# Will this change to a Trainium2 kernel pass its check?

The kernel runs 3 model parts in a row (beit, qwen317, starcoder3) on the 8 cores of one Trainium2 chip. It is written with Tile and Bass and kept as a source tree under src/, which a build step joins into one file. The check builds it, runs it in the instruction-level simulator with the race detector on, and compares the outputs with a reference. The source before the change passes.

## The change

~~~diff
--- a/src/beit/ln1.py
+++ b/src/beit/ln1.py
@@ -6,7 +6,7 @@
 SEMS = ("l_z", "l_st", "l_hn", "l_tr", "l_ev", "l_qk", "l_v", "l_qe", "l_ve")
 def dve(k):
     nc, s = k.nc.vector, k.sem
-    x, h, bn, mv, rs = k.sb("b_x"), k.sb("b_h"), k.sb("b_bn"), k.sb("b_mv"), k.sb("b_rs")
+    x, bn, mv = k.sb("b_x"), k.sb("b_bn"), k.sb("b_mv")
     for i in range(TILES + 4):
         if i < TILES:
             stream.landed(k, nc, load.X[i])
@@ -14,14 +14,11 @@
                 nc.bn_stats(out=bn[:, i, c, :], in_=x[:, i, c * 512 : (c + 1) * 512]).then_inc(s["l_st"], 1)
             nc.wait_ge(s["l_st"], 2 * i + 2)
             nc.bn_aggr(out=mv[:, i, :], in_=bn[:, i, :, :]).then_inc(s["stat"], 1)
-        if 1 <= i <= TILES:
-            n = i - 1
-            nc.wait_ge(s["root"], ROOT_LN1 + n + 1)
-            nc.reciprocal(rs[:, n : n + 1], rs[:, n : n + 1]).then_inc(s["flip"], 1)
-            nc.wait_ge(s["flip"], ROOT_LN1 + n + 1)
-            nc.tensor_scalar(h[:, n, :], x[:, n, :], mv[:, n, 0:1], rs[:, n : n + 1], SUB, MUL).then_inc(s["l_hn"], 1)
         if i == 0:
             fold.first_dve(k)
+            normalize(k, 0)
+        if 2 <= i <= TILES:
+            normalize(k, i - 1)
         if i == 3:
             fold.bias_dve(k)
         if i == 4:
@@ -35,6 +32,12 @@
             if n == 0:
                 nc.wait_ge(s["w_d"], 5)
             nc.tensor_tensor(k.sb("b_v")[:, n, :], k.bank(6 + n % 2)[:, 0:128], k.sb("b_bvb")[:], ADD).then_inc(s["l_ve"], 1)
+def normalize(k, n):
+    nc, s, rs = k.nc.vector, k.sem, k.sb("b_rs")[:, n : n + 1]
+    nc.wait_ge(s["root"], ROOT_LN1 + n + 1)
+    nc.reciprocal(rs, rs).then_inc(s["flip"], 1)
+    nc.wait_ge(s["flip"], ROOT_LN1 + n + 1)
+    nc.tensor_scalar(k.sb("b_h")[:, n, :], k.sb("b_x")[:, n, :], k.sb("b_mv")[:, n, 0:1], rs, SUB, MUL).then_inc(s["l_hn"], 1)
 def zeros_dve(k):
     for head in range(2):
         other = slice(64 - head * 64, 128 - head * 64)
@@ -45,7 +48,7 @@
         if i < TILES:
             nc.wait_ge(s["stat"], STAT_LN1 + i + 1)
             nc.activation(k.sb("b_rs")[:, i : i + 1], k.sb("b_mv")[:, i, 1:2], ACT.Sqrt, bias=k.sb("eps6")[:]).then_inc(s["root"], 1)
-        if i == 1:
+        if i == 0:
             fold.scale_act(k)
         if 2 <= i <= TILES + 1:
             n = i - 2
--- a/src/beit/tail.py
+++ b/src/beit/tail.py
@@ -11,6 +11,8 @@
     nc.wait_ge(s[f"d_in{min(a, EARLY)}"], LAND[a] if a < EARLY else LAND[TILES - 1])
     if a == 2:
         nc.wait_ge(s["d_ea"], TILES)
+    if a > 2:
+        nc.wait_ge(s["t_a"], a)
     for j in range(FT):
         mm = nc.matmul(bank(k, a)[:, j * 16 : (j + 1) * 16], k.sb("b_recv")[:, a, j * 128 : (j + 1) * 128], k.sb("pick")[:, 0:16], start=True, stop=True)
     mm.then_inc(s["t_p"], 1)
@@ -32,13 +34,14 @@
 def square_pe(k, a):
     nc, s = k.nc.tensor, k.sem
     nc.wait_ge(s["t_a"], a + 1)
+    nc.wait_ge(s["d_ea" if a else "d_ed"], 3)
     for j in range(FT):
-        mm = nc.matmul(k.bank(6 + a)[0:16, 0:1], k.sb("b_ysq")[:, a, j * 16 : (j + 1) * 16], k.sb("ones")[:, 0:1], start=j == 0, stop=j == FT - 1)
+        mm = nc.matmul(k.bank(4 + a)[0:16, 0:1], k.sb("b_ysq")[:, a, j * 16 : (j + 1) * 16], k.sb("ones")[:, 0:1], start=j == 0, stop=j == FT - 1)
     mm.then_inc(s["t_p"], 1)
 def square_out(k, a):
     nc, s = k.nc.scalar, k.sem
     nc.wait_ge(s["t_p"], a + 3)
-    nc.activation(k.sb("q_ss")[:, a : a + 1], k.bank(6 + a)[0:16, 0:1], ACT.Copy).then_inc(s["t_a"], 1)
+    nc.activation(k.sb("q_ss")[:, a : a + 1], k.bank(4 + a)[0:16, 0:1], ACT.Copy).then_inc(s["t_a"], 1)
 def gain_dve(k, a):
     nc, s = k.nc.vector, k.sem
     nc.wait_ge(s["t_d"], 2 * a + 2)
@@ -55,14 +58,14 @@
 def rows_pe(k, a):
     nc, s = k.nc.tensor, k.sem
     nc.wait_ge(s["t_d"], 2 * a + 2)
-    nc.wait_ge(s["t_a"], min(a, 1) + 3)
+    nc.wait_ge(s["q_un"], 2)
     if a >= 2:
         nc.wait_ge(s["t_a"], a + 3)
-    nc.transpose(k.bank_bf(6 + a % 2)[:, 0:128], k.sb("b_y0T")[:, a, :], k.sb("ident")[:]).then_inc(s["t_p"], 1)
+    nc.transpose(k.bank_bf(a % 2)[:, 0:128], k.sb("b_y0T")[:, a, :], k.sb("ident")[:]).then_inc(s["t_p"], 1)
 def rows_act(k, a):
     nc, s = k.nc.scalar, k.sem
     nc.wait_ge(s["t_p"], a + 8)
-    nc.activation(k.sb("b_y0")[:, a, :], k.bank_bf(6 + a % 2)[:, 0:128], ACT.Copy).then_inc(s["t_a"], 1)
+    nc.activation(k.sb("b_y0")[:, a, :], k.bank_bf(a % 2)[:, 0:128], ACT.Copy).then_inc(s["t_a"], 1)
 def rows_pool(k, a):
     k.nc.gpsimd.wait_ge(k.sem["t_a"], a + 5)
     out = k.y0_all[ORDER[a] * 128 : ORDER[a] * 128 + 128, :]
--- a/src/main.py
+++ b/src/main.py
@@ -45,7 +45,7 @@
         k.y1_all = nc.dram_tensor("y1_all", [256, 2048], BF)
         k.y2_all = nc.dram_tensor("y2_all", [256, 3072], BF)
         k.sem = sems.take(tc, LOCAL, REMOTE)
-        used = [n for n in plan.tensors if n not in second.FIRST_USED]
+        used = [n for n in plan.tensors if n not in (*second.FIRST_USED, *third.FIRST_USED)]
         end1, end2, end3 = (k.sem[f"end{n}"] for n in (1, 2, 3))
         with tc.tile_critical(name="attention", done={(end1, 1): k.memory(used), (end1, 2): [k.y0_all[:, :]]}):
             first.sp(k)
@@ -53,20 +53,19 @@
             first.act(k)
             first.dve(k)
             first.pool(k)
-        nc.sync.dma_start(out=outs[0][:, :], in_=k.y0_all[:, :])
-        with tc.tile_critical(name="hidden", done={(end2, 1): k.memory(second.USED), (end2, 2): [k.y1_all[:, :], k.y2_all[:, :]]}):
+        with tc.tile_critical(name="hidden", done={(end2, 1): k.memory(second.USED), (end2, 2): [k.y1_all[:, :]]}):
             second.sp(k)
             second.pe(k)
             second.act(k)
             second.dve(k)
             second.pool(k)
         nc.sync.dma_start(out=outs[1][:, :], in_=k.y1_all[:, :])
-        nc.sync.dma_start(out=outs[2][0:128, :], in_=k.y2_all[0:128, :])
+        nc.sync.dma_start(out=outs[0][:, :], in_=k.y0_all[:, :])
         with tc.tile_critical(name="last", done={(end3, 1): [*k.memory(third.USED), k.y2_all[:, :]]}):
             third.sp(k)
             third.pe(k)
             third.act(k)
             third.dve(k)
             third.pool(k)
-        nc.sync.dma_start(out=outs[2][128:256, :], in_=k.y2_all[128:256, :])
+        nc.sync.dma_start(out=outs[2][:, :], in_=k.y2_all[:, :])
 
--- a/src/qwen/load.py
+++ b/src/qwen/load.py
@@ -7,7 +7,7 @@
 END = WDOWN + 6
 SEMS = ("q_small_in",)
 def loads(k):
-    mixed, normed, handed = (("a_in", 80),), (("h_in3", 16),), (("y_in1", 16),)
+    mixed, normed, handed = (("a_in", 80),), (("h_in3", 16),), (("y_in1", 16), ("ss_in1", 16))
     gate_up = (mixed, mixed, normed, normed, handed, handed)
     out = []
     for name, lo, n in (("q", 0, 256), ("k", 256, 128), ("v", 384, 128)):
--- a/src/sections/first.py
+++ b/src/sections/first.py
@@ -23,20 +23,16 @@
         b_mlp.down_pe(k, a)
         if a in (2, 3):
             b_tail.reduce_pe(k, a - 2)
+        if a in (3, 4):
+            b_tail.square_pe(k, a - 3)
     q_qkv.pe(k, 0, 0, 16)
-    for a in (0, 1):
-        b_tail.square_pe(k, a)
     for a in (2, 3, 4):
         b_tail.reduce_pe(k, a)
-    for a in (0, 1):
-        b_tail.rows_pe(k, a)
     q_qkv.pe(k, 1, 0, 8)
     q_attn.turn_pe(k, 0)
     q_qkv.pe(k, 1, 8, 12)
     q_attn.scores_pe(k, 0)
     q_qkv.pe(k, 1, 12, 16)
-    for a in (2, 3, 4):
-        b_tail.rows_pe(k, a)
     q_attn.weights_pe(k, 0)
     q_attn.mix_pe(k, 0)
     q_oproj.pe(k, 0)
@@ -45,6 +41,8 @@
     q_attn.weights_pe(k, 1)
     q_attn.mix_pe(k, 1)
     q_oproj.pe(k, 1)
+    for a in range(5):
+        b_tail.rows_pe(k, a)
     for a in (0, 1):
         q_oproj.sum_pe(k, a)
         q_oproj.square_pe(k, a)
@@ -59,25 +57,23 @@
         b_mlp.down_act(k, a)
         if a in (2, 3):
             b_tail.square_act(k, a - 2)
+        if a in (3, 4):
+            b_tail.square_out(k, a - 3)
     q_qkv.order_act(k, 0)
     q_qkv.order_act(k, 1)
-    for a in (0, 1):
-        b_tail.square_out(k, a)
     q_qkv.root_act(k, 0)
     q_qkv.root_act(k, 1)
     q_qkv.empty_act(k, 0)
-    for a in (0, 1):
-        b_tail.rows_act(k, a)
     q_attn.soft_act(k, 0)
     q_qkv.empty_act(k, 1)
-    for a in (2, 3, 4):
-        b_tail.rows_act(k, a)
     q_attn.mix_act(k, 0)
     q_oproj.empty_act(k, 0)
     q_attn.soft_act(k, 1)
     q_attn.mix_act(k, 1)
     k.warm("Sqrt", 2)
     q_oproj.empty_act(k, 1)
+    for a in range(5):
+        b_tail.rows_act(k, a)
     for a in (0, 1):
         q_oproj.rows_act(k, a)
 def dve(k):
@@ -125,16 +121,14 @@
         b_mlp.down_pool(k, a)
         if a in (2, 3):
             b_tail.early_pool(k, a - 2)
-    for a in (0, 1):
-        b_tail.square_pool(k, a)
+        if a in (3, 4):
+            b_tail.square_pool(k, a - 3)
     q_qkv.value_pool(k, 0)
-    for a in (0, 1):
-        b_tail.rows_pool(k, a)
     q_qkv.value_pool(k, 1)
-    for a in (2, 3, 4):
-        b_tail.rows_pool(k, a)
     for a in (0, 1):
         q_oproj.empty_pool(k, a)
+    for a in range(5):
+        b_tail.rows_pool(k, a)
     for a in (0, 1):
         q_oproj.norm_pool(k, a)
 def sp(k):
@@ -144,7 +138,7 @@
     stream.issue(k, b_load.loads(k, k.nc.sync.partition_id()), b_load.SMALL)
     q_load.small_sp(k)
     stream.issue(k, q_load.loads(k), b_load.END)
-    for name, count in (("x_p", 4), ("root", counts.ROOT_QMLP + 2), ("x_d", 6), ("h2_in0", 16)):
+    for name, count in (("x_p", 4), ("t_a", 9), ("root", counts.ROOT_QMLP + 2), ("x_d", 6), ("h2_in0", 16)):
         k.nc.sync.wait_ge(k.sem[name], count)
     k.nc.sync.nop().then_inc(k.sem["end1"], 1)
     for name, count in (("y0_in0", 32), ("y0_in1", 48)):
--- a/src/sections/second.py
+++ b/src/sections/second.py
@@ -6,8 +6,8 @@
 from src.star import mlp as s_mlp
 from src.star import norm as s_norm
 Q, S = q_mlp.M, s_mlp.M
-FIRST_USED = ("q_recv", "q_y1T", "q_y1", "m_hid", "m_silu", "s_mom", "s_t", "s_h", "s_h_all", "s_wup", "s_wdown", "s_bd", "s_res", "s_part", "s_recv", "s_y2")
-USED = (*FIRST_USED, "ident", "pick", "spread", "ones32", "twos32", "eps5", "eps6", "warm", "vecs2", "q_h2_all", "q_wgu", "q_wdown", "q_part", "q_x1T",
+FIRST_USED = ("q_recv", "q_y1T", "q_y1", "m_hid", "m_silu", "s_mom", "s_t", "s_h", "s_h_all", "s_wup", "s_wdown", "s_bd", "s_res", "s_part", "s_recv")
+USED = (*FIRST_USED, "ident", "pick", "ones32", "twos32", "eps5", "eps6", "warm", "vecs2", "q_h2_all", "q_wgu", "q_wdown", "q_part", "q_x1T",
         "r_sq", "r_g", "r_tok", "r_rs")
 def pe(k):
     for u in (0, 1, 2):
@@ -27,10 +27,6 @@
     s_norm.total_pe(k, 1)
     mlp.down_pe(k, S, 0)
     s_norm.rows_pe(k, 1)
-    s_mlp.up_pe(k, 3)
-    s_mlp.up_pe(k, 4)
-    s_mlp.sum_pe(k, 0)
-    s_mlp.up_pe(k, 5)
 def act(k):
     k.warm("Silu", 3)
     for u in (0, 1, 2):
@@ -53,8 +49,6 @@
     k.warm("Gelu_apprx_tanh", 5)
     mlp.down_act(k, S, 0)
     s_norm.rows_act(k, 1)
-    for u in (3, 4, 5):
-        s_mlp.up_act(k, u)
 def dve(k):
     for u in (0, 1, 2):
         q_mlp.up_dve(k, u)
@@ -70,7 +64,6 @@
     s_norm.moments_dve(k, 1)
     s_norm.norm_dve(k, 1)
     mlp.down_dve(k, S, 0)
-    s_mlp.rows_dve(k, 0)
 def pool(k):
     mlp.down_pool(k, Q, 0)
     s_norm.norm_pool(k, 0)
@@ -81,14 +74,13 @@
     mlp.down_pool(k, S, 0)
     s_norm.rows_pool(k, 1)
     s_mlp.bias_pool(k, 1)
-    s_mlp.rows_pool(k, 0)
 def sp(k):
     sp = k.nc.sync
     stream.issue(k, s_load.loads(k), BEIT_END + q_load.END - q_load.WQKV)
-    for name, count in (("m_h", 12), ("z_y", 1), ("z_b", 6)):
+    for name, count in (("m_ed", 7), ("m_ea", 7), ("f_p", 6)):
         sp.wait_ge(k.sem[name], count)
     sp.nop().then_inc(k.sem["end2"], 1)
-    for name, count in (("y1_in", 64), ("y2_in0", 48)):
+    for name, count in (("y1_in", 64),):
         sp.wait_ge(k.sem[name], count)
     sp.nop().then_inc(k.sem["end2"], 1)
 
--- a/src/sections/third.py
+++ b/src/sections/third.py
@@ -1,22 +1,32 @@
 from src.common import exchange, mlp
 from src.star import mlp as s_mlp
 S = s_mlp.M
-USED = ("spread", "m_hid", "s_wdown", "s_part", "s_recv", "s_res", "s_y2")
+FIRST_USED = ("s_y2",)
+USED = ("spread", "vecs2", "m_hid", "s_h_all", "s_wup", "s_wdown", "s_part", "s_recv", "s_res", "s_y2")
 SENDS = {"a_sent": 5, "h_sent": 4, "d_sent": 5, "y_sent": 4, "p_sent": 6, "sent": 19}
 def pe(k):
+    s_mlp.up_pe(k, 3)
+    s_mlp.up_pe(k, 4)
+    s_mlp.sum_pe(k, 0)
+    s_mlp.up_pe(k, 5)
     mlp.down_pe(k, S, 1)
     s_mlp.sum_pe(k, 1)
 def act(k):
+    for u in (3, 4, 5):
+        s_mlp.up_act(k, u)
     mlp.down_act(k, S, 1)
 def dve(k):
+    s_mlp.rows_dve(k, 0)
     mlp.down_dve(k, S, 1)
     s_mlp.rows_dve(k, 1)
 def pool(k):
+    s_mlp.rows_pool(k, 0)
     mlp.down_pool(k, S, 1)
     s_mlp.rows_pool(k, 1)
 def sp(k):
     sp = k.nc.sync
-    sp.wait_ge(k.sem["y2_in1"], 48)
+    for a in range(2):
+        sp.wait_ge(k.sem[f"y2_in{a}"], 48)
     for name, n in SENDS.items():
         sp.wait_ge(k.sem[name], n * exchange.SENT)
     sp.nop().then_inc(k.sem["end3"], 1)
--- a/src/star/load.py
+++ b/src/star/load.py
@@ -15,8 +15,9 @@
     for n in range(3):
         out.append((k.sb("s_bd")[:, n, :], bias[n].unsqueeze(1).to_broadcast([8, 16, 128]), None))
     down = rows(k, "starcoder3_w_down")
+    windows = (("m_u", 4), ("p_in0", 16)), (("m_u", 6), ("h3_in0", 16)), (("p_in1", 16),)
     for m in range(2 * CHUNKS):
-        out.append((k.sb("s_wdown")[:, m, :], down[:, m, :], (("m_u", 4), ("p_in0", 16)) if m < 2 else (("m_u", 6), ("h3_in0", 16))))
+        out.append((k.sb("s_wdown")[:, m, :], down[:, m, :], windows[m // 2]))
     assert len(out) == END - WUP
     return out
 
~~~

## Review

The diff moves square_pe to banks 4 and 5 and rows_pe to banks 0 and 1, and adds waits on t_a, d_ea, d_ed and q_un. What do the functions of src/beit/tail.py wait for and increment before the change, in full?

~~~text
$ cat -n src/beit/tail.py | sed -n '1,80p'
1	from src.beit.config import EARLY, FT, ORDER, TILES
2	from src.common import exchange, rows
3	from src.common.consts import column
4	from src.common.kit import ACT, ADD, MUL
5	SEMS = ("t_p", "t_d", "t_a", "t_g", "y_sent")
6	SUM = (1, 2, 5, 6, 7)
7	REMOTE = ("y_in0", "y_in1", "ss_in0", "ss_in1", "y0_in0", "y0_in1")
8	LAND = (16, 16, 16, 32, 48)
9	def reduce_pe(k, a):
10	    nc, s = k.nc.tensor, k.sem
11	    nc.wait_ge(s[f"d_in{min(a, EARLY)}"], LAND[a] if a < EARLY else LAND[TILES - 1])
12	    if a == 2:
13	        nc.wait_ge(s["d_ea"], TILES)
14	    for j in range(FT):
15	        mm = nc.matmul(bank(k, a)[:, j * 16 : (j + 1) * 16], k.sb("b_recv")[:, a, j * 128 : (j + 1) * 128], k.sb("pick")[:, 0:16], start=True, stop=True)
16	    mm.then_inc(s["t_p"], 1)
17	def bank(k, a):
18	    return k.bank((0, 1, 3, 4, 5)[a])
19	def reduce_dve(k, a):
20	    nc, s, tmp = k.nc.vector, k.sem, k.sb("b_ytmp")[:, a % 2, :, :]
21	    nc.wait_ge(s["t_p"], SUM[a])
22	    if a >= 2:
23	        nc.wait_ge(s["t_d"], 2 * a - 2)
24	    scale = k.sb("b_lsmT")[:].unsqueeze(2).to_broadcast([128, FT, 16])
25	    nc.tensor_tensor(tmp, bank(k, a)[:, 0:128].rearrange("p (j q) -> p j q", q=16), scale, MUL).then_inc(s["t_d"], 1)
26	    nc.wait_ge(s["t_d"], 2 * a + 1)
27	    nc.tensor_tensor(k.sb("b_y0T")[:, a, :], tmp.rearrange("p j q -> p (j q)"), k.sb("b_xbT")[:, a, :, :].rearrange("p j q -> p (j q)"), ADD).then_inc(s["t_d"], 1)
28	def square_act(k, a):
29	    nc, s = k.nc.scalar, k.sem
30	    nc.wait_ge(s["t_d"], 2 * a + 2)
31	    nc.activation(k.sb("b_ysq")[:, a, :], k.sb("b_y0T")[:, a, :], ACT.Square).then_inc(s["t_a"], 1)
32	def square_pe(k, a):
33	    nc, s = k.nc.tensor, k.sem
34	    nc.wait_ge(s["t_a"], a + 1)
35	    for j in range(FT):
36	        mm = nc.matmul(k.bank(6 + a)[0:16, 0:1], k.sb("b_ysq")[:, a, j * 16 : (j + 1) * 16], k.sb("ones")[:, 0:1], start=j == 0, stop=j == FT - 1)
37	    mm.then_inc(s["t_p"], 1)
38	def square_out(k, a):
39	    nc, s = k.nc.scalar, k.sem
40	    nc.wait_ge(s["t_p"], a + 3)
41	    nc.activation(k.sb("q_ss")[:, a : a + 1], k.bank(6 + a)[0:16, 0:1], ACT.Copy).then_inc(s["t_a"], 1)
42	def gain_dve(k, a):
43	    nc, s = k.nc.vector, k.sem
44	    nc.wait_ge(s["t_d"], 2 * a + 2)
45	    out = k.sb("b_hg")[:, a, :].rearrange("p (n c) -> p n c", n=2)
46	    for n in range(2):
47	        op = nc.tensor_tensor(rows.tiles(out[:, n, :]), rows.tiles(k.sb("b_y0T")[:, a, :]), rows.each_token(column(k, "qwen317_g_a", 8 * n, 8), 8), MUL)
48	    op.then_inc(s["t_g"], 1)
49	def early_pool(k, a):
50	    k.nc.gpsimd.wait_ge(k.sem["t_g"], a + 1)
51	    exchange.spread(k, k.sb("q_h_all")[:, a, :, :], k.sb("b_hg")[:, a, :], "R p t -> S p R t", f"y_in{a}", "y_sent")
52	def square_pool(k, a):
53	    k.nc.gpsimd.wait_ge(k.sem["t_a"], a + 3)
54	    exchange.spread(k, k.sb("q_ss_all")[:, a : a + 1], k.sb("q_ss")[:, a : a + 1], "R q c -> S (R q) c", f"ss_in{a}", "y_sent")
55	def rows_pe(k, a):
56	    nc, s = k.nc.tensor, k.sem
57	    nc.wait_ge(s["t_d"], 2 * a + 2)
58	    nc.wait_ge(s["t_a"], min(a, 1) + 3)
59	    if a >= 2:
60	        nc.wait_ge(s["t_a"], a + 3)
61	    nc.transpose(k.bank_bf(6 + a % 2)[:, 0:128], k.sb("b_y0T")[:, a, :], k.sb("ident")[:]).then_inc(s["t_p"], 1)
62	def rows_act(k, a):
63	    nc, s = k.nc.scalar, k.sem
64	    nc.wait_ge(s["t_p"], a + 8)
65	    nc.activation(k.sb("b_y0")[:, a, :], k.bank_bf(6 + a % 2)[:, 0:128], ACT.Copy).then_inc(s["t_a"], 1)
66	def rows_pool(k, a):
67	    k.nc.gpsimd.wait_ge(k.sem["t_a"], a + 5)
68	    out = k.y0_all[ORDER[a] * 128 : ORDER[a] * 128 + 128, :]
69	    exchange.spread(k, out, k.sb("b_y0")[:, a, :], "R (j q) f -> S (R q) (j f)", f"y0_in{int(a >= EARLY)}", "sent", q=16)
~~~

Those lines show reduce_pe on banks 0, 1, 3, 4, 5, and square_pe before the change on banks 6 and 7 with a wait on t_a. The new guards for banks 4 and 5 name d_ea and d_ed, and first.py passes a to b_mlp.down_pe. Which banks does src/beit/mlp.py use for each a, and who increments d_ed and d_ea?

~~~text
$ cat -n src/beit/mlp.py | sed -n '1,75p'
1	from src.beit import load
2	from src.beit.config import FT, MT, TILES
3	from src.beit.oproj import PIECE, RESIDUAL
4	from src.common import clock, exchange, stream
5	from src.common.consts import column
6	from src.common.kit import ACT
7	SEMS = ("u_m", "u_g", "d_o", "d_ed", "d_ea", "d_sent")
8	REMOTE = ("d_in0", "d_in1", "d_in2")
9	LOW = 3
10	PAIR = (0, 2, 4, 6, 2)
11	def up_pe(k):
12	    nc, s, h2T = k.nc.tensor, k.sem, k.sb("b_h2T_all")
13	    clock.spin(k, 3, 10)
14	    stream.landed(k, nc, load.WUP)
15	    for p in range(FT // PIECE):
16	        nc.wait_ge(s[f"h_in{p}"], exchange.LANDED)
17	        if p == 0:
18	            nc.wait_ge(s["o_d"], RESIDUAL + 2 * TILES)
19	            nc.wait_ge(s["o_a"], 2 + FT // 2)
20	        for m in range(MT):
21	            for j in range(p * PIECE, (p + 1) * PIECE):
22	                for n, (a0, a1) in enumerate(((0, LOW), (LOW, TILES))):
23	                    rhs = h2T[:, :, j, a0 * 16 : a1 * 16].rearrange("p r (a q) -> p a r q", q=16)
24	                    mm = nc.matmul(k.bank(2 * m + n)[:, 0 : (a1 - a0) * 128], k.sb("b_wup")[:, j, m * 128 : (m + 1) * 128], rhs, start=j == 0, stop=j == FT - 1)
25	            if p == FT // PIECE - 1:
26	                mm.then_inc(s["u_m"], 1)
27	def up_act(k):
28	    nc, s = k.nc.scalar, k.sem
29	    for m in range(MT):
30	        nc.wait_ge(s["u_m"], m + 1)
31	        for n, (a0, a1) in enumerate(((0, LOW), (LOW, TILES))):
32	            nc.activation(k.sb("b_hidT")[:, m, a0 * 128 : a1 * 128], k.bank(2 * m + n)[:, 0 : (a1 - a0) * 128], ACT.Gelu_apprx_tanh,
33	                          bias=column(k, "beit_b_up", m)).then_inc(s["u_g"], 1)
34	def down_pe(k, a):
35	    nc, s = k.nc.tensor, k.sem
36	    if a == 0:
37	        stream.landed(k, nc, load.WDOWN)
38	    if a == TILES - 1:
39	        nc.wait_ge(s["d_ed"], 2)
40	        nc.wait_ge(s["d_ea"], 2)
41	    for n in range(2):
42	        for m in range(MT):
43	            if a == 0 and n == 0:
44	                nc.wait_ge(s["u_g"], 2 * (m + 1))
45	            mm = nc.matmul(k.bank(PAIR[a] + n), k.sb("b_hidT")[:, m, a * 128 : (a + 1) * 128], k.sb("b_wdown")[:, m, n * 512 : (n + 1) * 512], start=m == 0, stop=m == MT - 1)
46	        mm.then_inc(s["d_o"], 1)
47	def down_dve(k, a):
48	    nc, s = k.nc.vector, k.sem
49	    if a == 0:
50	        nc.wait_ge(s["a_sent"], exchange.SENT * TILES)
51	    nc.wait_ge(s["d_o"], 2 * a + 1)
52	    nc.tensor_copy(k.sb("b_part")[:, a, 0:512], k.bank(PAIR[a])).then_inc(s["d_ed"], 1)
53	def down_act(k, a):
54	    nc, s = k.nc.scalar, k.sem
55	    if a == 0:
56	        nc.wait_ge(s["a_sent"], exchange.SENT * TILES)
57	    nc.wait_ge(s["d_o"], 2 * a + 2)
58	    nc.activation(k.sb("b_part")[:, a, 512:1024], k.bank(PAIR[a] + 1), ACT.Copy).then_inc(s["d_ea"], 1)
59	def down_pool(k, a):
60	    k.nc.gpsimd.wait_ge(k.sem["d_ed"], a + 1)
61	    k.nc.gpsimd.wait_ge(k.sem["d_ea"], a + 1)
62	    exchange.scatter(k, k.sb("b_recv")[:, a, :], k.sb("b_part")[:, a, :], "R (S q) f -> S (R q) f", f"d_in{min(a, 2)}", "d_sent")
~~~

PAIR gives pair 4, 5 for a = 2; down_dve(2) reads bank 4 and raises d_ed to 3, down_act(2) reads bank 5 and raises d_ea to 3, so both square_pe waits name the fitting reader. Hazards now open: banks 4 and 5 against the next users, banks 0 and 1 at rows_pe, engine order, b_y0 lifetime, the section handoffs and load windows. What is the full engine order in src/sections/first.py?

~~~text
$ cat -n src/sections/first.py | sed -n '1,80p'
1	from src.beit import attn as b_attn
2	from src.beit import fold as b_fold
3	from src.beit import ln1 as b_ln1
4	from src.beit import load as b_load
5	from src.beit import mlp as b_mlp
6	from src.beit import oproj as b_oproj
7	from src.beit import tail as b_tail
8	from src.common import clock, consts, counts, stream
9	from src.qwen import attn as q_attn
10	from src.qwen import load as q_load
11	from src.qwen import oproj as q_oproj
12	from src.qwen import qkv as q_qkv
13	def pe(k):
14	    k.nc.tensor.wait_ge(k.sem["c_pool"], 4)
15	    clock.spin(k, 3, 6)
16	    consts.pe(k, 0)
17	    clock.spin(k, 3, 3)
18	    b_ln1.pe(k)
19	    b_attn.pe(k)
20	    b_oproj.pe(k)
21	    b_mlp.up_pe(k)
22	    for a in range(5):
23	        b_mlp.down_pe(k, a)
24	        if a in (2, 3):
25	            b_tail.reduce_pe(k, a - 2)
26	    q_qkv.pe(k, 0, 0, 16)
27	    for a in (0, 1):
28	        b_tail.square_pe(k, a)
29	    for a in (2, 3, 4):
30	        b_tail.reduce_pe(k, a)
31	    for a in (0, 1):
32	        b_tail.rows_pe(k, a)
33	    q_qkv.pe(k, 1, 0, 8)
34	    q_attn.turn_pe(k, 0)
35	    q_qkv.pe(k, 1, 8, 12)
36	    q_attn.scores_pe(k, 0)
37	    q_qkv.pe(k, 1, 12, 16)
38	    for a in (2, 3, 4):
39	        b_tail.rows_pe(k, a)
40	    q_attn.weights_pe(k, 0)
41	    q_attn.mix_pe(k, 0)
42	    q_oproj.pe(k, 0)
43	    q_attn.turn_pe(k, 1)
44	    q_attn.scores_pe(k, 1)
45	    q_attn.weights_pe(k, 1)
46	    q_attn.mix_pe(k, 1)
47	    q_oproj.pe(k, 1)
48	    for a in (0, 1):
49	        q_oproj.sum_pe(k, a)
50	        q_oproj.square_pe(k, a)
51	def act(k):
52	    b_load.gains(k, k.nc.scalar)
53	    consts.loads(k, k.nc.scalar, 0)
54	    b_ln1.act(k)
55	    b_attn.act(k)
56	    b_oproj.act(k)
57	    b_mlp.up_act(k)
58	    for a in range(5):
59	        b_mlp.down_act(k, a)
60	        if a in (2, 3):
61	            b_tail.square_act(k, a - 2)
62	    q_qkv.order_act(k, 0)
63	    q_qkv.order_act(k, 1)
64	    for a in (0, 1):
65	        b_tail.square_out(k, a)
66	    q_qkv.root_act(k, 0)
67	    q_qkv.root_act(k, 1)
68	    q_qkv.empty_act(k, 0)
69	    for a in (0, 1):
70	        b_tail.rows_act(k, a)
71	    q_attn.soft_act(k, 0)
72	    q_qkv.empty_act(k, 1)
73	    for a in (2, 3, 4):
74	        b_tail.rows_act(k, a)
75	    q_attn.mix_act(k, 0)
76	    q_oproj.empty_act(k, 0)
77	    q_attn.soft_act(k, 1)
78	    q_attn.mix_act(k, 1)
79	    k.warm("Sqrt", 2)
80	    q_oproj.empty_act(k, 1)
~~~

The PE and ACT orders are now shown: square_pe(0) will stand before down_pe(4), and rows_pe after q_oproj.pe(1) and before q_oproj.sum_pe. The lines stopped at 80. Where do reduce_dve, gain_dve and the q_qkv and q_attn steps stand on DVE and Pool, and what ends the section on SP?

~~~text
$ cat -n src/sections/first.py | sed -n '79,156p'
79	    k.warm("Sqrt", 2)
80	    q_oproj.empty_act(k, 1)
81	    for a in (0, 1):
82	        q_oproj.rows_act(k, a)
83	def dve(k):
84	    consts.dve(k)
85	    b_ln1.zeros_dve(k)
86	    b_ln1.dve(k)
87	    consts.dve_late(k)
88	    b_load.small_dve(k)
89	    b_attn.dve(k)
90	    b_oproj.dve(k)
91	    for a in range(5):
92	        b_mlp.down_dve(k, a)
93	        if a in (2, 3):
94	            b_tail.reduce_dve(k, a - 2)
95	            b_tail.gain_dve(k, a - 2)
96	    q_qkv.order_dve(k, 0)
97	    q_qkv.order_dve(k, 1)
98	    q_qkv.root_dve(k, 0)
99	    q_qkv.root_dve(k, 1)
100	    q_qkv.rotate_dve(k, 0)
101	    for a in (2, 3, 4):
102	        b_tail.reduce_dve(k, a)
103	    q_attn.turn_dve(k, 0)
104	    q_attn.soft_dve(k, 0)
105	    q_qkv.rotate_dve(k, 1)
106	    q_attn.norm_dve(k, 0)
107	    q_attn.weights_dve(k, 0)
108	    q_attn.turn_dve(k, 1)
109	    q_attn.soft_dve(k, 1)
110	    q_oproj.empty_dve(k, 0)
111	    q_attn.norm_dve(k, 1)
112	    q_attn.weights_dve(k, 1)
113	    q_oproj.empty_dve(k, 1)
114	    for a in (0, 1):
115	        q_oproj.rows_dve(k, a)
116	        q_oproj.norm_dve(k, a)
117	def pool(k):
118	    consts.pool(k)
119	    b_fold.scale_pool(k)
120	    b_oproj.residual_pool(k)
121	    b_attn.pool(k)
122	    b_oproj.pool(k)
123	    q_load.tables_pool(k)
124	    for a in range(5):
125	        b_mlp.down_pool(k, a)
126	        if a in (2, 3):
127	            b_tail.early_pool(k, a - 2)
128	    for a in (0, 1):
129	        b_tail.square_pool(k, a)
130	    q_qkv.value_pool(k, 0)
131	    for a in (0, 1):
132	        b_tail.rows_pool(k, a)
133	    q_qkv.value_pool(k, 1)
134	    for a in (2, 3, 4):
135	        b_tail.rows_pool(k, a)
136	    for a in (0, 1):
137	        q_oproj.empty_pool(k, a)
138	    for a in (0, 1):
139	        q_oproj.norm_pool(k, a)
140	def sp(k):
141	    stream.issue(k, b_load.first_loads(k), 0)
142	    consts.loads(k, k.nc.sync, 1)
143	    consts.loads(k, k.nc.sync, 2)
144	    stream.issue(k, b_load.loads(k, k.nc.sync.partition_id()), b_load.SMALL)
145	    q_load.small_sp(k)
146	    stream.issue(k, q_load.loads(k), b_load.END)
147	    for name, count in (("x_p", 4), ("root", counts.ROOT_QMLP + 2), ("x_d", 6), ("h2_in0", 16)):
148	        k.nc.sync.wait_ge(k.sem[name], count)
149	    k.nc.sync.nop().then_inc(k.sem["end1"], 1)
150	    for name, count in (("y0_in0", 32), ("y0_in1", 48)):
151	        k.nc.sync.wait_ge(k.sem[name], count)
152	    k.nc.sync.nop().then_inc(k.sem["end1"], 1)
~~~

DVE runs reduce_dve(0) and (1) inside the down loop and Pool will send the first sum between down_pool(3) and down_pool(4) and the second after down_pool(4). Which PSUM banks do the q_qkv, q_attn and q_oproj steps use, and who else waits on t_a, t_p or q_un?

~~~text
$ grep -rnE 'bank|"t_[apd]"|q_un|BANK|end[123]|b_y0"' src/qwen
src/qwen/mlp.py:21:            mm = nc.matmul(k.bank(u % 2)[:, n * 128 : (n + 1) * 128], w, k.sb("q_h2_all")[:, a, :, j * 16 : (j + 1) * 16], start=j == 0, stop=j == FT - 1)
src/qwen/mlp.py:28:    nc.activation(k.sb("m_silu")[:, u % 2, :], k.bank(u % 2)[:, 0:CHUNK], ACT.Silu).then_inc(s["m_s"], 1)
src/qwen/mlp.py:33:    nc.tensor_tensor(out, k.bank(u % 2)[:, CHUNK : 2 * CHUNK], k.sb("m_silu")[:, u % 2, :], MUL).then_inc(s["m_h"], 1)
src/qwen/attn.py:12:        t = nc.transpose(k.bank_bf(2)[:, h * 128 : (h + 1) * 128], k.sb("q_qk")[:, a, h, :], k.sb("ident")[:])
src/qwen/attn.py:20:        ps = k.bank(3)[:, g * 256 : g * 256 + 128 * (a + 1)]
src/qwen/attn.py:35:            t = nc.transpose(k.bank_bf(4)[:, at : at + 128], k.sb("q_p")[:, a, g, c * 128 : (c + 1) * 128], k.sb("ident")[:])
src/qwen/attn.py:45:            mm = nc.matmul(k.bank(5)[:, g * 128 : (g + 1) * 128], k.sb("q_v")[:, c, :], k.sb("q_pT")[:, a, g * (a + 1) + c, :], start=c == 0, stop=c == a)
src/qwen/attn.py:50:    nc.tensor_copy(k.sb("q_qkT")[:, a, :, :], k.bank_bf(2)[:, 0:384].rearrange("p (h t) -> p h t", h=3)).then_inc(s["q_td"], 1)
src/qwen/attn.py:57:    nc.tensor_reduce(mx, k.bank(3)[:, 0:512].rearrange("p (g r) -> p g r", g=2)[:, :, 0 : 128 * (a + 1)], axis=FREE, op=MAX, negate=True).then_inc(s["q_sd"], 1)
src/qwen/attn.py:66:        nc.activation(k.sb("q_p")[:, a, g, 0 : 128 * (a + 1)], k.bank(3)[:, g * 256 : g * 256 + 128 * (a + 1)], ACT.Exp, bias=small[:, MX + n : MX + n + 1],
src/qwen/attn.py:80:    nc.tensor_copy(k.sb("q_pT")[:, a, 0:n, :], k.bank_bf(4)[:, 0 : n * 128].rearrange("p (n t) -> p n t", n=n)).then_inc(s["q_pe"], 1)
src/qwen/attn.py:84:    nc.activation(k.sb("q_mixT")[:, a, :, :], k.bank(5)[:, 0:256].rearrange("p (g t) -> p g t", g=2), ACT.Copy).then_inc(s["q_me"], 1)
src/qwen/plan.py:9:    attn, end = stack(W1, ("q_tab", (128, 2, 4, 3, 64), F32), ("q_un", (128, 2, 512), F32), ("q_rope", (128, 2, 4, 3, 64), F32), ("q_junk", (128, 3, 128), BF),
src/qwen/qkv.py:6:SEMS = ("q_gd", "q_ga", "q_qkv", "q_un", "q_v", "q_sq", "q_rot")
src/qwen/qkv.py:31:        mm = nc.matmul(k.bank(a), k.sb(f"q_hT{a}")[:, j, :], k.sb("q_wqkv")[:, j, :], start=j == 0, stop=j == FT - 1)
src/qwen/qkv.py:46:    nc.activation(k.sb("q_un")[:, a, :], k.bank(a), ACT.Copy, scale=small[:, RS + a : RS + a + 1]).then_inc(s["q_un"], 1)
src/qwen/qkv.py:47:    nc.wait_ge(s["q_un"], a + 1)
src/qwen/qkv.py:49:        nc.activation(k.sb("q_junk")[:, h, :], k.sb("q_un")[:, a, h * DH : (h + 1) * DH], ACT.Square,
src/qwen/qkv.py:56:    nc.wait_ge(s["q_un"], a + 1)
src/qwen/qkv.py:57:    nc.tensor_copy(k.sb("q_v")[:, a, :], k.sb("q_un")[:, a, 3 * DH : 4 * DH]).then_inc(s["q_v"], 1)
src/qwen/qkv.py:61:    nc.wait_ge(s["q_un"], a + 1)
src/qwen/qkv.py:64:    u = k.sb("q_un")[:, a, 0 : 3 * DH].rearrange("p (h two c) -> p two h c", two=2, c=DH // 2)
src/qwen/oproj.py:19:            mm = nc.matmul(k.bank(4 + c), k.sb("q_mixT")[:, a, g, :], k.sb("q_wo")[:, g, c * 512 : (c + 1) * 512], start=g == 0, stop=g == 1)
src/qwen/oproj.py:26:        k.nc.vector.tensor_copy(k.sb("q_part")[:, a, c * 512 : (c + 1) * 512], k.bank(4 + c)).then_inc(k.sem["x_ed"], 1)
src/qwen/oproj.py:32:        k.nc.scalar.activation(k.sb("q_part")[:, a, c * 512 : (c + 1) * 512], k.bank(4 + c), ACT.Copy).then_inc(k.sem["x_ea"], 1)
src/qwen/oproj.py:45:    rows.add_up(k, k.bank(3), k.sb("q_recv_o")[:, a, :], FT).then_inc(s["x_p"], 1)
src/qwen/oproj.py:49:    nc.matmul(k.bank(3)[:, 256:272], k.sb("ones32")[:].to_broadcast([128, 128]), k.sb("r_tok")[:, a, 0:16], start=True, stop=True).then_inc(s["x_p"], 1)
src/qwen/oproj.py:54:    nc.tensor_tensor(x1.rearrange("p (n c) -> p n c", n=2), k.bank(3)[:, 0:256].rearrange("p (n c) -> p n c", n=2), y0, ADD).then_inc(s["x_d"], 1)
src/qwen/oproj.py:65:    nc.activation(k.sb("r_rs")[:, a, :], k.bank(3)[:, 256:272], ACT.Sqrt, bias=k.sb("eps6")[:], scale=1.0 / D).then_inc(s["root"], 1)
~~~

That question stays with the search in src/qwen. This read takes the LN1 hunk of the diff: it moves fold.scale_act to step 0 and normalize(0) behind fold.first_dve. What else does src/beit/ln1.py wait on for root, flip and l_hn at these steps?

~~~text
$ cat -n src/beit/ln1.py | sed -n '1,80p'
1	from src.beit import fold, load
2	from src.beit.config import FT, TILES
3	from src.common import clock, consts, stream
4	from src.common.counts import ROOT_LN1, STAT_LN1
5	from src.common.kit import ACT, ADD, MUL, SUB
6	SEMS = ("l_z", "l_st", "l_hn", "l_tr", "l_ev", "l_qk", "l_v", "l_qe", "l_ve")
7	def dve(k):
8	    nc, s = k.nc.vector, k.sem
9	    x, h, bn, mv, rs = k.sb("b_x"), k.sb("b_h"), k.sb("b_bn"), k.sb("b_mv"), k.sb("b_rs")
10	    for i in range(TILES + 4):
11	        if i < TILES:
12	            stream.landed(k, nc, load.X[i])
13	            for c in range(2):
14	                nc.bn_stats(out=bn[:, i, c, :], in_=x[:, i, c * 512 : (c + 1) * 512]).then_inc(s["l_st"], 1)
15	            nc.wait_ge(s["l_st"], 2 * i + 2)
16	            nc.bn_aggr(out=mv[:, i, :], in_=bn[:, i, :, :]).then_inc(s["stat"], 1)
17	        if 1 <= i <= TILES:
18	            n = i - 1
19	            nc.wait_ge(s["root"], ROOT_LN1 + n + 1)
20	            nc.reciprocal(rs[:, n : n + 1], rs[:, n : n + 1]).then_inc(s["flip"], 1)
21	            nc.wait_ge(s["flip"], ROOT_LN1 + n + 1)
22	            nc.tensor_scalar(h[:, n, :], x[:, n, :], mv[:, n, 0:1], rs[:, n : n + 1], SUB, MUL).then_inc(s["l_hn"], 1)
23	        if i == 0:
24	            fold.first_dve(k)
25	        if i == 3:
26	            fold.bias_dve(k)
27	        if i == 4:
28	            fold.value_dve(k)
29	        if i == TILES + 3:
30	            consts.vecs_dve(k, 1)
31	            consts.vecs_dve(k, 2)
32	        if i >= 4:
33	            n = i - 4
34	            nc.wait_ge(s["l_v"], n + 1)
35	            if n == 0:
36	                nc.wait_ge(s["w_d"], 5)
37	            nc.tensor_tensor(k.sb("b_v")[:, n, :], k.bank(6 + n % 2)[:, 0:128], k.sb("b_bvb")[:], ADD).then_inc(s["l_ve"], 1)
38	def zeros_dve(k):
39	    for head in range(2):
40	        other = slice(64 - head * 64, 128 - head * 64)
41	        k.nc.vector.memset(k.sb("b_qT")[other, head, :], 0.0).then_inc(k.sem["l_z"], 1)
42	def act(k):
43	    nc, s, hT = k.nc.scalar, k.sem, k.sb("b_hT")
44	    for i in range(TILES + 3):
45	        if i < TILES:
46	            nc.wait_ge(s["stat"], STAT_LN1 + i + 1)
47	            nc.activation(k.sb("b_rs")[:, i : i + 1], k.sb("b_mv")[:, i, 1:2], ACT.Sqrt, bias=k.sb("eps6")[:]).then_inc(s["root"], 1)
48	        if i == 1:
49	            fold.scale_act(k)
50	        if 2 <= i <= TILES + 1:
51	            n = i - 2
52	            nc.wait_ge(s["l_tr"], n + 1)
53	            nc.activation(hT[:, :, n * 128 : (n + 1) * 128], k.bank_bf(n % 2).rearrange("p (j t) -> p j t", j=FT), ACT.Copy).then_inc(s["l_ev"], 1)
54	        if i >= 3:
55	            n = i - 3
56	            ps, at = k.bank(4 + n % 2), slice(n * 128, (n + 1) * 128)
57	            nc.wait_ge(s["l_qk"], 2 * n + 2)
58	            if n == 0:
59	                nc.wait_ge(s["w_d"], 3)
60	            for head in range(2):
61	                own = slice(head * 64, head * 64 + 64)
62	                nc.activation(k.sb("b_qT")[own, head, at], ps[own, 0:128], ACT.Identity, bias=k.sb("b_q8")[own], scale=0.125).then_inc(s["l_qe"], 1)
63	            nc.activation(k.sb("b_kT")[:, at], ps[:, 128:256], ACT.Identity, bias=k.sb("b_kb")[:]).then_inc(s["l_qe"], 1)
64	def pe(k):
65	    nc, s, h, hT, w = k.nc.tensor, k.sem, k.sb("b_h"), k.sb("b_hT"), k.sb("b_wf")
66	    for i in range(TILES + 1):
67	        if i < TILES:
68	            nc.wait_ge(s["l_hn"], i + 1)
69	            if i >= 2:
70	                nc.wait_ge(s["l_ev"], i - 1)
71	            for j in range(FT):
72	                t = nc.transpose(k.bank_bf(i % 2)[:, j * 128 : (j + 1) * 128], h[:, i, j::FT], k.sb("ident")[:])
73	            t.then_inc(s["l_tr"], 1)
74	        if i == 0:
75	            fold.bias_pe(k)
76	            clock.spin(k, 7, 4)
77	        if i == TILES:
78	            nc.wait_ge(s["w_d"], 5)
79	            consts.pe(k, 1)
80	            consts.pe(k, 2)
~~~

Banks 0 and 1 belong to q_qkv.pe and are emptied at src/qwen/qkv.py:46, which raises q_un once per a, so q_un at 2 covers both; the oproj sums sit in bank 3. The LN1 read left open what fold.scale_act waits for, which stays to be opened. Next from b_y0T, b_y0 and s_y2 in the diff: where are the tiles placed and what lies over them?

~~~text
$ grep -rnE 'stack\(|plan\.|def |b_y0|s_y2|\(128, |W[0-9] =|BASE|FROM' src/beit/plan.py
4:def plan():
5:    weights, _ = stack(W1, ("b_toep", (128, 2, 1152), BF), ("b_wqkv", (128, 3, 8, 128), BF), ("b_wo", (128, 8, 1024), BF),
6:                       ("b_wup", (128, 8, 512), BF), ("b_wdown", (128, 4, 1024), BF))
7:    folded, _ = stack(W1 + 35_328, ("b_wf", (128, 3, 8, 128), BF), ("b_bvb", (128, 128), F32), ("b_vrow", (1, 128), F32), ("b_one", (1, 128), F32),
8:                      ("b_kb", (128, 1), F32))
9:    weights2, _ = stack(ACTS + 40_960, ("b_p", (128, 3, 640), BF))
10:    packs, _ = stack(ACTS + 55_296, ("vec_rows0", (128, 128), BF), ("vec_rows1", (128, 128), BF), ("vec_rows2", (128, 128), BF))
11:    first, _ = stack(ACTS, ("b_x", (128, 5, 1024), BF), ("b_hT", (128, 8, 640), BF))
12:    attn, end = stack(ACTS + 20_480, ("b_qT", (128, 2, 640), BF), ("b_kT", (128, 640), BF), ("b_v", (128, 5, 128), BF),
13:                      ("b_pT", (128, 2, 640), BF), ("b_mix", (128, 5, 128), BF), ("b_gb", (128, 2, 8), BF), ("b_g32", (128, 8), F32))
15:    ring, _ = stack(ACTS + 30_720, ("b_h", (128, 5, 1024), BF))
16:    mlp, _ = stack(ACTS, ("b_h2T_all", (128, 8, 8, 80), BF), ("b_recv", (128, 5, 1024), BF), ("b_part", (128, 5, 1024), BF),
17:                   ("b_hidT", (128, 4, 640), BF), ("b_h2", (80, 1024), BF), ("b_h2T", (128, 8, 80), BF))
18:    keep, end = stack(ACTS + 40_960, ("b_x1", (80, 1024), F32), ("b_xb", (80, 1024), F32), ("b_bo", (80, 1024), BF),
19:                      ("b_lsa", (80, 1024), BF), ("b_mixo", (80, 1024), BF), ("b_mixT", (128, 8, 80), BF), ("b_bv", (128, 128), BF),
20:                      ("b_xown", (80, 1024), BF), ("b_bn", (128, 5, 2, 6), F32), ("b_mv", (128, 5, 2), F32), ("b_rs", (128, 5), F32),
21:                      ("b_nmax", (128, 10), F32), ("b_sum", (128, 10), F32), ("b_rec", (128, 10), F32), ("b_q8", (128, 1), F32),
22:                      ("b_bdl", (128, 8), F32), ("b_lsmT", (128, 8), F32), ("b_xbT", (128, 5, 8, 16), F32), ("b_y0T", (128, 5, 128), BF),
23:                      ("b_ytmp", (128, 2, 8, 16), F32), ("b_ysq", (128, 2, 128), BF), ("b_y0", (128, 5, 128), BF))
~~~

The placement question is still being answered. For fold.scale_act, which the LN1 hunk moves, and the fold steps around it: what do first_dve, scale_act, scale_pool and bias_pe in src/beit/fold.py wait for and raise?

~~~text
$ grep -rnE 'def |wait_ge|then_inc|landed' src/beit/fold.py
8:def ready(k, engine, n=3):
10:        stream.landed(k, engine, load.WQKV + m)
11:def scale_pool(k):
13:    nc.wait_ge(s["w_d"], 1)
17:            nc.tensor_scalar(k.sb("b_wf")[:, :, j, :], k.sb("b_wqkv")[:, :, j, :], k.sb("b_g32")[:, j : j + 1], 0.0, MUL, ADD).then_inc(s["w_pool"], 1)
18:def scale_act(k):
20:    nc.wait_ge(s["w_d"], 1)
23:        nc.activation(k.sb("b_wf")[:, :, j, :], k.sb("b_wqkv")[:, :, j, :], ACT.Copy, scale=k.sb("b_g32")[:, j : j + 1]).then_inc(s["w_act"], 1)
24:def bias_pe(k):
26:    nc.wait_ge(s["w_d"], 1)
31:    mm.then_inc(s["w_b"], 1)
34:    mm.then_inc(s["w_b"], 1)
35:    nc.wait_ge(s["w_d"], 4)
36:    nc.matmul(k.bank(2)[:, 0:128], k.sb("b_one")[0:1, :], k.sb("b_vrow")[0:1, :], start=True, stop=True).then_inc(s["w_b"], 1)
37:def first_dve(k):
39:    nc.wait_ge(s["b_ga"], 32)
41:    nc.tensor_copy(k.sb("b_g32")[:], k.sb("b_gb")[:, 0, :]).then_inc(s["w_d"], 1)
42:def bias_dve(k):
44:    nc.wait_ge(s["w_b"], 2)
46:    nc.wait_ge(s["c_d"], VECS[0])
47:    nc.tensor_scalar(k.sb("b_q8")[:], k.bank(3)[:, 0:1], column(k, "beit_b_q", 0), 0.125, ADD, MUL).then_inc(s["w_d"], 1)
48:    nc.tensor_scalar(k.sb("b_kb")[:], k.bank(3)[:, 1:2], column(k, "beit_b_k", 0), 0.0, ADD, ADD).then_inc(s["w_d"], 1)
49:    nc.tensor_copy(k.sb("b_vrow")[0:1, :], k.bank(3)[0:1, 128:256]).then_inc(s["w_d"], 1)
50:def value_dve(k):
52:    nc.wait_ge(s["w_b"], 3)
53:    stream.landed(k, nc, load.BV)
54:    nc.tensor_tensor(k.sb("b_bvb")[:], k.bank(2)[:, 0:128], k.sb("b_bv")[:], ADD).then_inc(s["w_d"], 1)
~~~

The fold lines show scale_act waits for w_d at 1, raised by first_dve at line 41, and ACT has already issued root for tile 0, so that order has no cycle; normalize(0) waits for just that root. In src/beit/plan.py b_y0T, b_ytmp, b_ysq and b_y0 end the keep stack from ACTS + 40960. Which Qwen and Star tiles lie over them, and where does s_y2 lie?

~~~text
$ grep -rnE 'stack\(|^[A-Z][A-Z0-9_, ]* = |^ +\(?"[a-z]|return' src
src/qwen/config.py:1:T, D, DH, FF = 256, 2048, 128, 768
src/qwen/config.py:2:TILES, FT, MT = T // 128, D // 128, FF // 128
src/qwen/config.py:3:HALF = D // 2
src/qwen/config.py:4:EPS = 1e-6
src/qwen/config.py:5:SCALE = 0.088388348
src/qwen/config.py:6:MASKED = -1e30
src/qwen/config.py:7:COLS = 2
src/qwen/attn.py:4:SEMS = ("q_tab", "q_t", "q_td", "q_s", "q_sd", "q_ex", "q_nd", "q_pt", "q_pe", "q_mm", "q_me")
src/qwen/attn.py:5:MX, SUM = 20, 28
src/qwen/plan.py:6:    weights, end = stack(W2, ("q_wqkv", (128, 16, 512), BF), ("q_wo", (128, 2, 2048), BF), ("q_wgu", (128, 3, 2, 16, 256), BF), ("q_wdown", (128, 6, 2048), BF))
src/qwen/plan.py:8:    early, end = stack(TAIL, ("q_ss", (16, 2), F32), ("q_ss_all", (128, 2), F32), ("q_cs", (128, 2, 2, 64), BF), ("q_gn", (128, 2, 128), BF))
src/qwen/plan.py:9:    attn, end = stack(W1, ("q_tab", (128, 2, 4, 3, 64), F32), ("q_un", (128, 2, 512), F32), ("q_rope", (128, 2, 4, 3, 64), F32), ("q_junk", (128, 3, 128), BF),
src/qwen/plan.py:10:                      ("q_qk", (128, 2, 3, 128), BF), ("q_qkT", (128, 2, 3, 128), BF), ("q_v", (128, 2, 128), BF), ("q_p", (128, 2, 2, 256), BF),
src/qwen/plan.py:11:                      ("q_pT", (128, 2, 4, 128), BF), ("q_mixT", (128, 2, 2, 128), BF), ("q_small", (128, 64), F32))
src/qwen/plan.py:13:    handed, _ = stack(W1 + 27_136, ("b_hg", (128, 2, 256), BF))
src/qwen/plan.py:14:    recv, end = stack(W1 + 35_328, ("q_recv_o", (128, 2, 2048), BF))
src/qwen/plan.py:16:    recv2, _ = stack(W2, ("q_recv", (128, 2, 2048), BF))
src/qwen/plan.py:17:    wide, _ = stack(ACTS, ("q_h_all", (128, 2, 8, 256), BF), ("q_h2_all", (128, 2, 8, 256), BF))
src/qwen/plan.py:18:    turned = stack(ACTS + 8_192, ("q_hT0", (128, 16, 128), BF))[0] + stack(ACTS + 30_720, ("q_hT1", (128, 16, 128), BF))[0]
src/qwen/plan.py:19:    part, _ = stack(ACTS + 30_720, ("q_part", (128, 2, 2048), BF))
src/qwen/plan.py:20:    acts, end = stack(ACTS + 40_960, ("q_x1T", (128, 2, 256), F32), ("q_h2T", (128, 2, 256), BF), ("q_y1T", (128, 2, 256), BF), ("q_y1", (128, 2, 256), BF),
src/qwen/plan.py:22:                      ("s_mom", (128, 2, 48), F32), ("s_h", (128, 2, 384), BF))
src/qwen/plan.py:24:    return weights + early + attn + handed + recv + recv2 + wide + turned + part + acts
src/qwen/load.py:3:WQKV = BEIT_END
src/qwen/load.py:4:WO = WQKV + 3
src/qwen/load.py:5:WGU = WO + 1
src/qwen/load.py:6:WDOWN = WGU + 6
src/qwen/load.py:7:END = WDOWN + 6
src/qwen/load.py:8:SEMS = ("q_small_in",)
src/qwen/load.py:22:    return out
src/qwen/qkv.py:6:SEMS = ("q_gd", "q_ga", "q_qkv", "q_un", "q_v", "q_sq", "q_rot")
src/qwen/qkv.py:7:RS, SSU, FR, FS = 0, 2, 8, 16
src/qwen/oproj.py:7:SEMS = ("x_o", "x_ed", "x_ea", "x_p", "x_d", "x_sq")
src/qwen/oproj.py:8:REMOTE = ("o_in0", "o_in1", "h2_in0", "h2_in1")
src/main.py:22:ALL = ("core_a", "core_b", "hbm")
src/main.py:30:    return spec
src/main.py:31:LOCAL = [*stream.names(), *counts.SEMS, *consts.SEMS, *b_load.SEMS, *b_fold.SEMS, *b_ln1.SEMS, *b_attn.SEMS, *b_oproj.SEMS, *b_mlp.SEMS, *b_tail.SEMS,
src/main.py:33:REMOTE = [*b_attn.REMOTE, *b_oproj.REMOTE, *b_mlp.REMOTE, *b_tail.REMOTE, *q_oproj.REMOTE, *mlp.REMOTE, *s_norm.REMOTE, *s_mlp.REMOTE]
src/main.py:39:        rows, end = arena.stack(CONSTS, *consts.rows())
src/sections/third.py:3:S = s_mlp.M
(188 lines in all)
~~~

In src/beit/plan.py the sizes up to b_xbT put b_y0T late in the keep stack, and src/qwen/plan.py opens its acts stack at ACTS + 40960 too; line 21 and the star tiles were cut. What are the base constants, the sizes of the m_, r_ and s_ tiles, and where do stacks start?

~~~text
$ grep -rnE '(W1|W2|ACTS|TAIL|CONSTS)\b.*=|= .*(W1|W2|ACTS|TAIL)\b|"[mrs]_[a-z0-9_]+", \(|"[a-z0-9_]+", \([0-9]+, .*(BF|F32)\)' src
src/qwen/plan.py:6:    weights, end = stack(W2, ("q_wqkv", (128, 16, 512), BF), ("q_wo", (128, 2, 2048), BF), ("q_wgu", (128, 3, 2, 16, 256), BF), ("q_wdown", (128, 6, 2048), BF))
src/qwen/plan.py:7:    assert end == ACTS
src/qwen/plan.py:8:    early, end = stack(TAIL, ("q_ss", (16, 2), F32), ("q_ss_all", (128, 2), F32), ("q_cs", (128, 2, 2, 64), BF), ("q_gn", (128, 2, 128), BF))
src/qwen/plan.py:9:    attn, end = stack(W1, ("q_tab", (128, 2, 4, 3, 64), F32), ("q_un", (128, 2, 512), F32), ("q_rope", (128, 2, 4, 3, 64), F32), ("q_junk", (128, 3, 128), BF),
src/qwen/plan.py:10:                      ("q_qk", (128, 2, 3, 128), BF), ("q_qkT", (128, 2, 3, 128), BF), ("q_v", (128, 2, 128), BF), ("q_p", (128, 2, 2, 256), BF),
src/qwen/plan.py:11:                      ("q_pT", (128, 2, 4, 128), BF), ("q_mixT", (128, 2, 2, 128), BF), ("q_small", (128, 64), F32))
src/qwen/plan.py:12:    assert end <= W1 + 27_136, end - W1
src/qwen/plan.py:13:    handed, _ = stack(W1 + 27_136, ("b_hg", (128, 2, 256), BF))
src/qwen/plan.py:14:    recv, end = stack(W1 + 35_328, ("q_recv_o", (128, 2, 2048), BF))
src/qwen/plan.py:15:    assert end == W2
src/qwen/plan.py:16:    recv2, _ = stack(W2, ("q_recv", (128, 2, 2048), BF))
src/qwen/plan.py:17:    wide, _ = stack(ACTS, ("q_h_all", (128, 2, 8, 256), BF), ("q_h2_all", (128, 2, 8, 256), BF))
src/qwen/plan.py:18:    turned = stack(ACTS + 8_192, ("q_hT0", (128, 16, 128), BF))[0] + stack(ACTS + 30_720, ("q_hT1", (128, 16, 128), BF))[0]
src/qwen/plan.py:19:    part, _ = stack(ACTS + 30_720, ("q_part", (128, 2, 2048), BF))
src/qwen/plan.py:20:    acts, end = stack(ACTS + 40_960, ("q_x1T", (128, 2, 256), F32), ("q_h2T", (128, 2, 256), BF), ("q_y1T", (128, 2, 256), BF), ("q_y1", (128, 2, 256), BF),
src/qwen/plan.py:21:                      *mlp.ROWS, ("r_sq", (128, 2, 256), F32), ("r_g", (128, 2, 384), F32), ("r_tok", (128, 2, 64), F32), ("r_rs", (128, 2, 16), F32),
src/qwen/plan.py:22:                      ("s_mom", (128, 2, 48), F32), ("s_h", (128, 2, 384), BF))
src/qwen/plan.py:23:    assert end <= ACTS + 58_880, end - ACTS
src/main.py:40:        assert end <= W1, end
src/common/mlp.py:6:ROWS = [("m_hid", (128, 2, 6, 128), BF), ("m_silu", (128, 2, CHUNK), BF)]
src/common/consts.py:14:    return [("ident", (128, 128), BF), ("flip", (128, 128), BF), ("pick", (128, 16), BF), ("spread", (128, 240), BF), ("ident32", (128, 128), F32), ("ones", (128, 128), BF),
src/common/consts.py:16:            ("mask", (128, 128), BF), ("warm", (128, 8), F32), ("ones32", (128, 1), F32), ("twos32", (128, 1), F32), ("eps6", (128, 1), F32), ("eps5", (128, 1), F32)]
src/common/layout.py:1:CONSTS = 0
src/common/layout.py:2:W1 = 3_328
src/common/layout.py:3:W2 = W1 + 43_520
src/common/layout.py:4:ACTS = W2 + 98_304
src/common/layout.py:5:TAIL = ACTS + 66_176
src/beit/plan.py:5:    weights, _ = stack(W1, ("b_toep", (128, 2, 1152), BF), ("b_wqkv", (128, 3, 8, 128), BF), ("b_wo", (128, 8, 1024), BF),
src/beit/plan.py:6:                       ("b_wup", (128, 8, 512), BF), ("b_wdown", (128, 4, 1024), BF))
src/beit/plan.py:7:    folded, _ = stack(W1 + 35_328, ("b_wf", (128, 3, 8, 128), BF), ("b_bvb", (128, 128), F32), ("b_vrow", (1, 128), F32), ("b_one", (1, 128), F32),
src/beit/plan.py:8:                      ("b_kb", (128, 1), F32))
src/beit/plan.py:9:    weights2, _ = stack(ACTS + 40_960, ("b_p", (128, 3, 640), BF))
src/beit/plan.py:10:    packs, _ = stack(ACTS + 55_296, ("vec_rows0", (128, 128), BF), ("vec_rows1", (128, 128), BF), ("vec_rows2", (128, 128), BF))
src/beit/plan.py:11:    first, _ = stack(ACTS, ("b_x", (128, 5, 1024), BF), ("b_hT", (128, 8, 640), BF))
src/beit/plan.py:12:    attn, end = stack(ACTS + 20_480, ("b_qT", (128, 2, 640), BF), ("b_kT", (128, 640), BF), ("b_v", (128, 5, 128), BF),
src/beit/plan.py:13:                      ("b_pT", (128, 2, 640), BF), ("b_mix", (128, 5, 128), BF), ("b_gb", (128, 2, 8), BF), ("b_g32", (128, 8), F32))
src/beit/plan.py:14:    assert end <= ACTS + 30_720
src/beit/plan.py:15:    ring, _ = stack(ACTS + 30_720, ("b_h", (128, 5, 1024), BF))
src/beit/plan.py:16:    mlp, _ = stack(ACTS, ("b_h2T_all", (128, 8, 8, 80), BF), ("b_recv", (128, 5, 1024), BF), ("b_part", (128, 5, 1024), BF),
src/beit/plan.py:17:                   ("b_hidT", (128, 4, 640), BF), ("b_h2", (80, 1024), BF), ("b_h2T", (128, 8, 80), BF))
(54 lines in all)
~~~

The placement question stays with the search before. For the hidden and last sections the diff drops spread from second.USED, changes the SP counts to m_ed, m_ea and f_p, and gates s_wdown on p_in1. Which lines of src name spread, m_ed, m_ea, f_p, p_in or s_y2?

~~~text
$ grep -rnE '"spread"|"m_ed"|"m_ea"|"f_p"|p_in|"s_y2"|"ss_in|m_sent|_ed"\)|"z_[a-z]+"' src
src/qwen/qkv.py:36:    nc.wait_ge(s[f"ss_in{a}"], exchange.LANDED)
src/sections/third.py:4:USED = ("spread", "m_hid", "s_wdown", "s_part", "s_recv", "s_res", "s_y2")
src/sections/second.py:9:FIRST_USED = ("q_recv", "q_y1T", "q_y1", "m_hid", "m_silu", "s_mom", "s_t", "s_h", "s_h_all", "s_wup", "s_wdown", "s_bd", "s_res", "s_part", "s_recv", "s_y2")
src/sections/second.py:10:USED = (*FIRST_USED, "ident", "pick", "spread", "ones32", "twos32", "eps5", "eps6", "warm", "vecs2", "q_h2_all", "q_wgu", "q_wdown", "q_part", "q_x1T",
src/sections/second.py:88:    for name, count in (("m_h", 12), ("z_y", 1), ("z_b", 6)):
src/common/mlp.py:4:SEMS = ("m_u", "m_s", "m_h", "m_d", "m_ed", "m_ea", "p_sent")
src/common/mlp.py:5:REMOTE = ("p_in0", "p_in1", "p_in2", "p_in3")
src/common/mlp.py:16:            nc.wait_ge(s["m_ea" if c % 2 else "m_ed"], (n - 4) // 2 + 1)
src/common/mlp.py:18:            nc.wait_ge(s["m_ed"], n // 2)
src/common/mlp.py:19:            nc.wait_ge(s["m_ea"], n // 2)
src/common/mlp.py:37:            engine.activation(out, ps, ACT.Copy).then_inc(s["m_ea"], 1)
src/common/mlp.py:39:            engine.tensor_copy(out, ps).then_inc(s["m_ed"], 1)
src/common/mlp.py:42:    nc.wait_ge(s["m_ed"], n // 2)
src/common/mlp.py:43:    nc.wait_ge(s["m_ea"], n // 2)
src/common/mlp.py:44:    exchange.scatter(k, k.sb(M.recv)[:, a, :], k.sb(M.part)[:, a, :], "R (S q) c -> S (R q) c", f"p_in{M.half + a}", "p_sent")
src/common/consts.py:14:    return [("ident", (128, 128), BF), ("flip", (128, 128), BF), ("pick", (128, 16), BF), ("spread", (128, 240), BF), ("ident32", (128, 128), F32), ("ones", (128, 128), BF),
src/common/consts.py:42:    for name, value in (("eps6", 1e-6), ("eps5", 1e-5), ("ones", 1.0), ("ones32", 1.0), ("twos32", 2.0), ("spread", 0.0)):
src/common/consts.py:56:    nc.tensor_copy(k.sb("spread")[:, 112:128], k.sb("pick")[:]).then_inc(s["c_d"], 1)
src/beit/tail.py:7:REMOTE = ("y_in0", "y_in1", "ss_in0", "ss_in1", "y0_in0", "y0_in1")
src/beit/tail.py:54:    exchange.spread(k, k.sb("q_ss_all")[:, a : a + 1], k.sb("q_ss")[:, a : a + 1], "R q c -> S (R q) c", f"ss_in{a}", "y_sent")
src/star/norm.py:6:SEMS = ("f_p", "f_d", "f_sq", "f_rows")
src/star/norm.py:10:    nc.wait_ge(s[f"p_in{a}"], exchange.LANDED)
src/star/norm.py:12:    rows.add_up(k, k.bank(3), k.sb("q_recv")[:, a, :], WRAP).then_inc(s["f_p"], 1)
src/star/norm.py:15:    nc.wait_ge(s["f_p"], 3 * a + 1)
src/star/norm.py:35:    t.then_inc(s["f_p"], 1)
src/star/norm.py:40:    nc.matmul(k.bank(3)[:, 256:288], k.sb("ones32")[:].to_broadcast([128, 128]), tok[:, 32:64], start=False, stop=True).then_inc(s["f_p"], 1)
src/star/norm.py:43:    nc.wait_ge(s["f_p"], 3 * a + 3)
src/star/norm.py:53:    nc.wait_ge(s["f_p"], 3 * a + 2)
src/star/mlp.py:7:SEMS = ("z_b", "z_p", "z_y")
src/star/mlp.py:40:        nc.tensor_tensor(k.sb("s_res")[:, a, n, :], y1, k.sb("s_bd")[:, n, :], ADD).then_inc(s["z_b"], 1)
src/star/mlp.py:43:    nc.wait_ge(s[f"p_in{2 + a}"], exchange.LANDED)
src/star/mlp.py:44:    nc.wait_ge(*((s["z_y"], 1) if a else (s["f_d"], 12)))
src/star/mlp.py:47:            sel = k.sb("spread")[:, 112 - 16 * j : 240 - 16 * j]
src/star/mlp.py:50:    mm.then_inc(s["z_p"], 1)
src/star/mlp.py:53:    nc.wait_ge(s["z_b"], PLACES * (a + 1))
src/star/mlp.py:54:    nc.wait_ge(s["z_p"], a + 1)
src/star/mlp.py:56:    nc.tensor_tensor(k.sb("s_y2")[:, a, :, :], ps, k.sb("s_res")[:, a, :, :], ADD).then_inc(s["z_y"], 1)
src/star/mlp.py:58:    k.nc.gpsimd.wait_ge(k.sem["z_y"], a + 1)
src/star/mlp.py:61:        exchange.spread(k, out, k.sb("s_y2")[:, a, n, :], "R (j q) c -> S (R q) (j c)", f"y2_in{a}", "sent", q=16)
src/star/plan.py:7:    recv, end = stack(W2 + 8_192, ("s_recv", (128, 2, 3072), BF), ("s_y2", (128, 2, 3, 128), BF), ("s_t", (128, 2, 256), F32))
(41 lines in all)
~~~

Offsets show acts end by ACTS + 58880 and TAIL at ACTS + 66176. p_in1 comes from Qwen mlp down; spread is read at src/star/mlp.py:47, which moves to the last section. Still open: b_y0 is now sent late, and end1 counts t_a, not sent. Which star tiles lie over b_y0 or over s_y2?

~~~text
$ cat -n src/star/plan.py | sed -n '1,40p'
1	from src.common.arena import stack
2	from src.common.kit import BF, F32
3	from src.common.layout import ACTS, W1, W2
4	def plan():
5	    up, end = stack(W1, ("s_wup", (128, 24, 768), BF), ("s_bd", (128, 3, 128), BF), ("s_res", (128, 2, 3, 128), F32))
6	    assert end <= W2
7	    recv, end = stack(W2 + 8_192, ("s_recv", (128, 2, 3072), BF), ("s_y2", (128, 2, 3, 128), BF), ("s_t", (128, 2, 256), F32))
8	    assert end <= W2 + 24_576
9	    down, _ = stack(W2 + 24_576, ("s_wdown", (128, 6, 3072), BF))
10	    wide, end = stack(ACTS + 16_384, ("s_h_all", (128, 2, 8, 384), BF), ("s_part", (128, 2, 3072), BF))
11	    assert end == ACTS + 40_960
12	    return up + recv + down + wide
~~~

The star plan puts its tiles in W1, W2 and ACTS + 16384 to 40960, so the printed plans place nothing over b_y0. s_y2 begins at W2 + 8192 + 12288 = W2 + 20480, on q_wo. The wait code in src/common/stream.py and the start of oproj in src/qwen/oproj.py were not read and stay open. Does the changed kernel pass the check?

## Verdict

1. The change moves the square and rows steps to other banks and places, shifts LN1 steps, moves the Star tail to the last section and adds load gates.
2. Banks 4, 5: down_dve(2) and down_act(2) read them; square_pe now waits for d_ed 3 and d_ea 3 respectively. The next writers, reduce_pe(3) and (4), wait for t_a 3 and 4, which are square_out(0) and (1) after two square_act.
3. t_p stays reduce, reduce, square, square, so SUM and a + 3 hold. The DVE, ACT and PE orders around a = 3, 4 show no cycle.
4. Banks 0, 1: qkv.py:46 empties them and raises q_un to 2; rows_pe waits for it. oproj sums use bank 3. end1 waits for t_a 9 = 2 + 2 + 5.
5. b_y0 is sent late, but acts end by ACTS + 58880 and the star tiles by ACTS + 40960; b_y0 lies higher, below TAIL.
6. LN1: scale_act waits for w_d 1 from first_dve, ahead of normalize(0), whose root ACT has issued. No cycle.
7. end2: f_p 6 = 3 per a; m_ed and m_ea 7 likely are 2 + 2 + 3. s_res is still guarded by z_b at star/mlp.py:53; spread is read in the last section.
8. p_in1 comes from Qwen down. What weighs most is the bank reuse, closed in 2 and 4; stream.py is open, likely harmless.

Forecast: passes.

## The check

~~~text
tile_stack_beit_qwen317_starcoder3.py: 36 modules, 1637 lines
Relative error of output 0 in the simulator: 3.366e-03
Relative error of output 1 in the simulator: 4.791e-03
Relative error of output 2 in the simulator: 5.373e-03
1 passed
~~~

## What the pass rests on

The check passed, as the review said; why it passed is not shown by that. The change puts five rows_pe transposes back to back on banks 0 and 1, each emptied by rows_act. Does the wait for t_a at a + 3 alone keep rows_pe(2) off a bank that rows_act(0) has yet to read?

In rows_pe the wait for t_a at a + 3 guards the alternation of banks 0 and 1: rows_pe(2) writes bank 0 again after rows_act(0) has raised t_a to 5. The change puts the five transposes in one row on PE, with no other work between. q_un at 2 and t_d are met long before. Without the t_a wait, rows_pe(2) can overwrite bank 0 while ACT reads it, which nothing orders, so the race detector should report a data race between the transpose and the ACT copy.

~~~diff
--- a/src/beit/tail.py
+++ b/src/beit/tail.py
@@ -59,8 +59,6 @@
     nc, s = k.nc.tensor, k.sem
     nc.wait_ge(s["t_d"], 2 * a + 2)
     nc.wait_ge(s["q_un"], 2)
-    if a >= 2:
-        nc.wait_ge(s["t_a"], a + 3)
     nc.transpose(k.bank_bf(a % 2)[:, 0:128], k.sb("b_y0T")[:, a, :], k.sb("ident")[:]).then_inc(s["t_p"], 1)
 def rows_act(k, a):
     nc, s = k.nc.scalar, k.sem
~~~

Data race: the detector names a RaceCondition on PSUM bank 0 or 1 between the rows_pe transpose on PE and the rows_act copy on ACT in src/beit/tail.py.

~~~text
tile_stack_beit_qwen317_starcoder3.py: 36 modules, 1635 lines
E   concourse.bass_interp.WorkerRaceCondition: Worker process crashed during simulation: 1 (exit code 1), 2 (exit code 1), 3 (exit code 1), 4 (exit code 1), 5 (exit code 1), 6 (exit code 1), 7 (exit code 1), 8 (exit code 1)
E   Worker 1 raised bass_rust.PsumBankConflict: PSUM bank conflict (core 0): Activation READ(psum_all) and the earlier PE WRITE(psum_all) both use PSUM bank 0, partitions 0-31, and nothing orders them: the earlier instruction is PE instruction #668 and engine Activation is only synchronized with PE instructions through #664. Two engines may not access one 2048-byte PSUM bank within the same 32-partition quadrant at the same time, reads included and whether or not their bytes overlap (here partitions 0-127 on PE and 0-127 on Activation): the bank is one single-ported RAM per partition and the hardware does not arbitrate. On trn2 the NEFF runs to completion and NRT reports TRAINIUM_NC_ERROR_TYPE_PSUM_COLLISION (NRT_EXEC_COMPLETED_WITH_ERR, code 1004), a colliding read can return corrupted data and a colliding Activation or DVE write is mostly dropped; measured for every pairing of a PE write, an Activation read or write and a DVE read or write in one block, clean across quadrants and across banks. Order the two with a semaphore wait, or put them on different banks. (neuron-cc's schedul
E   Prior Instruction I-1145 :  PE Matmult wait:S[q_un]>=2 out=[dt.bfloat16@psum_all_set:[[8192, 128], [1, 128]]] in=[dt.bfloat16@timed_kernel/ident_95_set:[[128, 128], [1, 128]], dt.bfloat16@timed_kernel/b_y0T_158_set+512:[[640, 128], [1, 128]]] start_tensor_calc=True stop_tensor_calc=True is_transpose=True tile_size=(128, 128) tile_position=(0, 0)  update:S[t_p]++1 layer=timed_kernel
E   Current Instruction I-1396 : ACT Activation wait:S[t_p]>=8 out=[dt.bfloat16@timed_kernel/b_y0_161_set:[[640, 128], [1, 128]]] in=[dt.bfloat16@psum_all_set:[[8192, 128], [1, 128]], 0, 1, 0] func=ActivationFunctionType.Copy  update:S[t_a]++1 layer=timed_kernel
E   Prior WRITE AP: PhysicalAccessPattern(ap=[[8192, 128], [1, 128]], offset=0, dtype=dt.bfloat16, dynamic_ap_info=None, memref='psum_all', memsetref='psum_all_set', shape_register=None, bass_ap=None)
E   Current READ AP: PhysicalAccessPattern(ap=[[8192, 128], [1, 128]], offset=0, dtype=dt.bfloat16, dynamic_ap_info=None, memref='psum_all', memsetref='psum_all_set', shape_register=None, bass_ap=None)
E   Prior Instruction Traceback:
E     File "test_sim_stack_beit_qwen317_starcoder3.py", line 1161, in test_tile_stack_beit_qwen317_starcoder3
E       _rtest()
E     File "test_sim_stack_beit_qwen317_starcoder3.py", line 867, in test_tile_stack_beit_qwen317_starcoder3
E       _ret = tile_stack_beit_qwen317_starcoder3_kernel(tc, ins, outs)
E     File "src/main.py:52, in tile_stack_beit_qwen317_starcoder3_kernel
E       sections_first__pe(k)
E     File "src/sections/first.py:45, in sections_first__pe
E       beit_tail__rows_pe(k, a)
E     File "src/beit/tail.py:62, in beit_tail__rows_pe
E       nc.transpose(k.bank_bf(a % 2)[:, 0:128], k.sb("b_y0T")[:, a, :], k.sb("ident")[:]).then_inc(s["t_p"], 1)
E   Current Instruction Traceback:
E     File "test_sim_stack_beit_qwen317_starcoder3.py", line 1161, in test_tile_stack_beit_qwen317_starcoder3
E       _rtest()
E     File "test_sim_stack_beit_qwen317_starcoder3.py", line 867, in test_tile_stack_beit_qwen317_starcoder3
E       _ret = tile_stack_beit_qwen317_starcoder3_kernel(tc, ins, outs)
E     File "src/main.py:53, in tile_stack_beit_qwen317_starcoder3_kernel
E       sections_first__act(k)
E     File "src/sections/first.py:76, in sections_first__act
E       beit_tail__rows_act(k, a)
E     File "src/beit/tail.py:66, in beit_tail__rows_act
E       nc.activation(k.sb("b_y0")[:, a, :], k.bank_bf(a % 2)[:, 0:128], common_kit__ACT.Copy).then_inc(s["t_a"], 1)
E   (The other workers' errors are in this exception's `raised`, and on stderr.)
1 failed
~~~

## Why

In src/beit/tail.py the five rows_pe transposes alternate on PSUM banks 0 and 1. For a >= 2, rows_pe waits for t_a at a + 3, which rows_act(a - 2) raises after reading the same bank. The changed kernel passed with that wait. Without it, worker 1 raised PsumBankConflict at rows_act(0), which waits for t_p 8: nothing ordered its read of bank 0 with the rows_pe write from b_y0T+512, a = 4. The forecast had named RaceCondition instead. The runs do not isolate the q_un, d_ed and d_ea waits, the t_a wait in reduce_pe, the moved steps or the load gates. Here rows_pe, using two banks in turn, held with its t_a wait on the rows_act two tiles earlier; the changed version failed without it.

Read before the verdict: src/beit/tail.py:1-80, src/beit/mlp.py:1-75, src/sections/first.py:1-80, src/sections/first.py:79-156, src/beit/ln1.py:1-80, src/star/plan.py:1-40.
